# Will this change to a Trainium2 kernel pass its check?

The kernel runs 3 model parts in a row (pythia410, gru, glmedge) on the 8 cores of one Trainium2 chip. It is written with Tile and Bass and kept as a source tree under src/, which a build step joins into one file. The check builds it, runs it in the instruction-level simulator with the race detector on, and compares the outputs with a reference. The source before the change passes.

## The change

~~~diff
--- a/src/common/exchange.py
+++ b/src/common/exchange.py
@@ -11,7 +11,8 @@
         g, (turn, i) = self.pool.eng, divmod(self.k, self.depth)
         self.k += 1
         self.pool.wait(*after)
-        ins = g.remote_dma_broadcast_einops(dst, src, remote_sem=self.arrive[i], local_sem=self.sent[i], **how)
+        g.remote_dma_broadcast_einops(dst, src, remote_sem=self.arrive[i], local_sem=self.sent[i], **how)
+        self.pool.mark(g.nop())
         return (self.arrive[i], 16 * (turn + 1)), (self.sent[i], g.remote_dma_broadcast_local_sem_inc * (turn + 1))
     def settle(self, lane):
         inc = self.pool.eng.remote_dma_broadcast_local_sem_inc
--- a/src/common/lanes.py
+++ b/src/common/lanes.py
@@ -1,7 +1,7 @@
 class Lane:
     def __init__(self, tc, eng, name, lanes):
         self.eng, self.sem, self.n, self.base, self.seen, self.last = eng, tc.alloc_semaphore(f"lane_{name}"), 0, 0, {}, -1
-        self.marks, self.lanes = [], lanes
+        self.marks, self.lanes, self.name = [], lanes, name
         lanes[self.sem.num] = self
     def mark(self, ins):
         at = int(ins.ins.name.split("-")[1])
@@ -20,9 +20,8 @@
                     self.eng.wait_ge(sem, n - base)
                 self.seen[sem.num] = n
 class Lanes:
-    def __init__(self, tc, name=""):
+    def __init__(self, tc):
         nc, lanes = tc.nc, {}
         for k, eng in (("pe", nc.tensor), ("act", nc.scalar), ("dve", nc.vector), ("pool", nc.gpsimd), ("sp", nc.sync)):
-            setattr(self, k, Lane(tc, eng, name + k, lanes))
-        self.all = list(lanes.values())
+            setattr(self, k, Lane(tc, eng, k, lanes))
 
--- a/src/common/sections.py
+++ b/src/common/sections.py
@@ -9,21 +9,24 @@
         for i in list(b.instructions)[before.get(b.name, 0):]:
             for pair in re.findall(r"sym_ap\(([\w/]+)\)|@([\w/]+?)_set", str(i)):
                 for n in names.intersection(pair):
-                    key = n, ENGINES[i.engine]
-                    out[key] = max(out.get(key, 0), int(i.name.split("-")[1]))
+                    last = out.setdefault(n, {})
+                    last[ENGINES[i.engine]] = max(last.get(ENGINES[i.engine], 0), int(i.name.split("-")[1]))
     return out
 def close(lanes, nc, before, tensors):
-    for lane in lanes.all:
+    work = [lanes.pe, lanes.act, lanes.dve, lanes.pool]
+    for lane in work:
         lane.wait((lane.sem, lane.n)) if lane.n > lane.base else None
         lane.mark(lane.eng.nop())
-    last, done = uses(nc, before, tensors), {}
-    for name in ENGINES.values():
-        lane = getattr(lanes, name)
-        done[lane.sem, lane.n - lane.base] = []
-        for t in tensors:
-            if (t.name, name) in last:
-                at = bisect_left(lane.marks, last[t.name, name]) + 1
-                done.setdefault((lane.sem, at), []).append(t[(slice(None),) * len(t.shape)])
+    last = uses(nc, before, tensors)
+    done = {(lane.sem, lane.n - lane.base): [] for lane in work}
+    for t in tensors:
+        used, ap = last.get(t.name, {}), t[(slice(None),) * len(t.shape)]
+        for lane in work:
+            if lane.name in used:
+                done.setdefault((lane.sem, bisect_left(lane.marks, used[lane.name]) + 1), []).append(ap)
+        if set(used) == {"sp"}:
+            done.setdefault((lanes.pool.sem, 1), []).append(ap)
+    for lane in work:
         lane.base, lane.marks = lane.n, []
     return done
 
--- a/src/glmedge/loads.py
+++ b/src/glmedge/loads.py
@@ -6,16 +6,16 @@
                for a, k in enumerate(("cos", "sin")) for r in range(2)]
 def keys(m, stream, i, q):
     src = i["k_past"].rearrange("b o (s j) e -> s (b o) j e", s=P)[:, 4 * q:4 * q + 4]
-    m.kc_in[q] = stream.load(m.kc[:, q % 2], src, m.kc_free[q % 2])
+    m.kc_in[q] = stream.pieces(m.kc[:, q % 2], src, 1, 2, m.kc_free[q % 2])
 def values(m, stream, i):
     src = i["v_past"].rearrange("b o (s j) e -> s (b o) j e", s=P)
     m.vc_in = stream.pieces(m.vc[:], src, 1, 12)
 def kv_weights(m, stream, i):
     m.wkv_in = [x for a, k in enumerate(("w_k", "w_v"))
-                for x in stream.pieces(m.wkv[:, :, a * P:(a + 1) * P], i[k].rearrange("(k p) c -> p k c", p=P), 1, 2)]
+                for x in stream.pieces(m.wkv[:, :, a * P:(a + 1) * P], i[k].rearrange("(k p) c -> p k c", p=P), 1, 4)]
 def q_weights(m, stream, i, half, *free):
     src, c = i["w_q"].rearrange("(k p) c -> p k c", p=P), slice(256 * half, 256 * half + 256)
     m.wq_in += stream.pieces(m.wq[:, :, c], src[:, :, c], 1, 8, *free)
 def out_weights(m, stream, i, *free):
-    m.wo_in = stream.pieces(m.wo[:], i["w_o"].rearrange("(k p) c -> p k c", p=P), 1, 4, *free)
+    m.wo_in = stream.pieces(m.wo[:], i["w_o"].rearrange("(k p) c -> p k c", p=P), 1, 8, *free)
 
--- a/src/glmedge/prepare.py
+++ b/src/glmedge/prepare.py
@@ -26,7 +26,7 @@
 def keys(L, m, k, ring, q):
     pe, lane = L.pe, L.act if q % 2 else L.dve
     bank = ring.take(pe)
-    pe.wait(m.kc_in[q], k.ready)
+    pe.wait(*m.kc_in[q], k.ready)
     out = bank.bf16(BF16, 8, P)
     for i in range(8):
         ins = turn(pe, out[:, i, :], m.kc[:, q % 2, i // 2, i % 2, :], k.ident)
--- a/src/gru/loads.py
+++ b/src/gru/loads.py
@@ -11,6 +11,6 @@
         src = i[k].rearrange("(k p) c -> p k c", p=P)
         setattr(m, w + "_in", [stream.load(getattr(m, w)[:, :, g, :], src[:, :, bass.ds(pid * P + g * 1024, P)]) for g in range(3)])
 def mlp(m, stream, i):
-    m.wo_in, m.wup_in, m.wdn_in = (stream.pieces(w[:], i[k].rearrange("(k p) c -> p k c", p=P), 1, n)
-                                   for w, k, n in ((m.wo, "w_o", 1), (m.wup, "w_mup", 2), (m.wdn, "w_mdown", 2)))
+    m.wup_in, m.wo_in, m.wdn_in = (stream.pieces(w[:], i[k].rearrange("(k p) c -> p k c", p=P), 1, n)
+                                   for w, k, n in ((m.wup, "w_mup", 4), (m.wo, "w_o", 2), (m.wdn, "w_mdown", 4)))
 
--- a/src/main.py
+++ b/src/main.py
@@ -69,8 +69,7 @@
                     getattr(w.X, n).settle(w.L.pool)
                 w.L.pool.wait(*w.hello)
             w.S.settle(w.L.sp)
-            if rows[0] is w.y0d[0]:
-                w.L.sp.wait((w.L.pe.sem, w.L.pe.n))
+            w.L.sp.wait((w.L.pe.sem, w.L.pe.n))
             done |= close(w.L, tc.nc, before, [*tensors, *rows_all])
         done, rows_in = {}, tc.alloc_semaphore(f"rows_in{len(w.rows_in)}")
         w.rows_in.append(rows_in)
--- a/src/pythia410/up.py
+++ b/src/pythia410/up.py
@@ -13,7 +13,5 @@
         act.wait(m.xT_done[c], m.hid_free[c % 2])
         m.hid_in[c] = act.mark(act.eng.activation(m.hid[:, c % 2, h, :], bank.f32(CH), ACT.Gelu_apprx_tanh, bias=m.bup[:, h:h + 1]))
         bank.free = (m.hid_in[c],)
-        if h == 3 and c < 4:
-            table(L, m, k)
         yield 1.0
 
--- a/src/schedule.py
+++ b/src/schedule.py
@@ -67,8 +67,9 @@
     for c in range(5):
         yield from up(w.L, w.p, w.k, w.ring, c)
 def tables(w):
-    table(w.L, w.p, w.k)
-    yield 0.0
+    while True:
+        table(w.L, w.p, w.k)
+        yield 0.0
 def fillers(w):
     while True:
         warm(w.L, w.ring, 2, w.k.ident[:], w.k.wide[:], w.k.rest)
@@ -114,23 +115,20 @@
     yield from output(L, e, k, ring, w.X, w.Q, w.pid, w.y2d)
 def later_loads(w):
     S, p, g, e = w.S, w.p, w.g, w.e
-    S.longest, S.ahead = 512, 8
     loads.down_weights(p, S, w.pi)
     yield 0.0
+    S.longest, S.ahead = 512, 8
+    S.lane.wait(p.land_in[1])
     loads.columns(p, S, w.pi, w.pid)
     g_loads.recurrent(g, S, w.gi, w.pid)
     yield 0.0
-    for q in range(2):
-        e_loads.keys(e, S, w.ei, q)
-    yield 0.0
+    S.ahead = 2
     g_loads.mlp(g, S, w.gi)
     yield 0.0
-    S.ahead = 3
-    for q in range(2, 6):
+    for q in range(6):
         e_loads.keys(e, S, w.ei, q)
         yield 0.0
         if q == 3:
-            S.lane.wait(*p.recv_in[1], g.h_in[1])
             e_loads.kv_weights(e, S, w.ei)
             e_loads.values(e, S, w.ei)
             yield 0.0
@@ -141,11 +139,11 @@
     e_loads.out_weights(e, S, w.ei, p.xT_done[4])
     yield 0.0
 ORDER = (
-    ("NPNPN FF N TP FF FF UU BB UU O LL BBBB T X",
-     "FF L O BBBB UU B FF UUX LT BFBBFBBBBBB",
-     "F O C BB F BBBB C T X G FF GG UU C BBBB M UU B KK LL BFBBFBBFGBFGGBBB 0",
-     "F C BB F BBBB C X O BBBB 0 G FF GG UU KK C BBBB L UU B 0 BFB0BFB0BFGBFGGBBB",
-     "L F C BB F BBBB C 0 BBBB 0 G FF GG UU C BBBB LLL UU B 1 BFBBFEBBFGB1FGGEBFBBF L"),
+    ("L NPNPN FF N TP FF FF UU BB UU A O L BBBB T X",
+     "FF O BBBB UU B FF UUX LLL A BFBBFBBBBBBT",
+     "F O C BB F BBBB C X UU FF C T UU BBBB G B GG A KK LLL BFBBFBBFGBFGGBBB",),
+    ("0 F C BB F BBBB C 0 M BBBB X O UU FF C UU KK BBBB G B GG A L 0 BFB0BFB0BFGBFGGBBB",),
+    ("LL F C BB F BBBB C 0 BBBB 0 UU FF C UU 1 BBBB G B GG A LL BFBBFEBBFGB1FGGEBFBBF",),
     ("C BB EEE BB 2 BB 1 BB C 1 G GG E 1 BB K E BB K E 2 BB E E BBBB C 1 2 E G GG B 2 E BB",),
     ("BB 2 E 3 BB E BBE B 3 3 E E 3 E 3 2 EEE",),
     ("CCC",),
@@ -154,7 +152,7 @@
 def parts(w):
     chains = dict(P=prepares(w), N=norms(w.L, w.p, w.k, w.ring), F=fronts(w), U=ups(w), X=spreads(w), B=backs(w), C=close(w), T=late_sends(w), O=others(w), G=gru_steps(w), W=fillers(w), A=tables(w),
                   M=g_prepare.mlp(w.L, w.g, w.v, w.ring), K=glm_keys(w), E=glm(w), L=later_loads(w))
-    rows = (w.y0d[0:3], 512), ([w.y0d[3], *w.y1d[0:2]], 512), ([w.y1d[2], w.y2d], 4096), ([w.y0d[4]], 4096), ([w.y1d[3]], 4096)
+    rows = ([w.y0d[0]], 512), ([w.y0d[1]], 512), ([w.y0d[2], w.y1d[0]], 512), ([w.y0d[3], w.y1d[1]], 512), ([w.y1d[2], w.y2d], 4096), ([w.y0d[4]], 4096), ([w.y1d[3]], 4096)
     chains |= {str(n): gru_rows(w, n) for n in range(len(GROUPS))}
     begin(w)
     for lines, done in zip(ORDER, rows, strict=True):
~~~

## Review

The diff's hunks rewrite close in src/common/sections.py and make the sp wait before its call in src/main.py unconditional. How does src/main.py build the sections, and which waits surround close and the allocation of the row semaphore?

~~~text
$ cat -n src/main.py | sed -n '25,104p'
25	    nc = tc.nc
26	    w = SimpleNamespace(L=None, rows_in=[])
27	    w.pi, w.gi, w.ei = ({n.removeprefix(c): a for n, a in ins.items() if n.startswith(c)} for c in (p_config.N, g_config.N, e_config.N))
28	    w.rows_of = {}
29	    w.y0d = [block(nc, w, 0, outs[0][256 * c:256 * c + 256, :]) for c in range(5)]
30	    w.y1d = [block(nc, w, 1, outs[1][64 * a:64 * b, :]) for a, b in g_config.GROUPS]
31	    w.y2d = block(nc, w, 2, outs[2][:, :])
32	    base = -(-nc.sbuf_base // 32) * 32
33	    with nc.sbuf_tensor("arena", [P, SIZE // 2], BF16), ExitStack() as stack:
34	        A = Arena(nc, base)
35	        fixed, at = A.table("k", consts.table() + vector_table(), 0)
36	        w.k = SimpleNamespace(**fixed)
37	        w.p, _, at = p_plan.place(A, at)
38	        w.g, at = g_plan.place(A, at)
39	        w.e, at = e_plan.place(A, at)
40	        print("arena end", at, "of", SIZE)
41	        banks = all_banks(nc, stack)
42	        w.ring, w.g.bank = Ring(banks[0:7]), banks[7]
43	        tensors = [r.t for r in banks] + [t for m in (w.k, w.p, w.g, w.e) for t in vars(m).values() if hasattr(t, "manual_sbuf_range")]
44	        store(tc, w, schedule.parts(w), tensors)
45	def block(nc, w, n, dst):
46	    d = nc.dram_tensor(f"rows_{len(w.rows_of)}_of_{n}", list(dst.shape), BF16)
47	    w.rows_of[d.name] = dst
48	    return d
49	def start(tc, w):
50	    w.L = L = Lanes(tc)
51	    w.S, w.Q = Stream(tc, L.sp, "w", 16), Stream(tc, L.act, "v", 12)
52	    w.X = SimpleNamespace(**{n: Channel(tc, L, n, d) for n, d in CHANNELS.items()}, first=ToFirst(tc, L, "first", len(schedule.ORDER), ("y0", "y1", "y1b", "y2")))
53	    w.v = Vectors(w.k)
54	    schedule.first_loads(w)
55	    w.pid = tc.nc.partition_id()
56	    w.hello = hello(tc, L)
57	    consts.make(L, w.k)
58	def store(tc, w, parts, tensors):
59	    rows_all, more = (*w.y0d, *w.y1d, w.y2d), True
60	    while more:
61	        done, before = {}, lengths(tc.nc)
62	        with tc.tile_critical(done=done):
63	            if w.L is None:
64	                start(tc, w)
65	            rows, longest = next(parts)
66	            more = rows[-1] is not w.y1d[-1]
67	            if not more:
68	                for n in CHANNELS:
69	                    getattr(w.X, n).settle(w.L.pool)
70	                w.L.pool.wait(*w.hello)
71	            w.S.settle(w.L.sp)
72	            if rows[0] is w.y0d[0]:
73	                w.L.sp.wait((w.L.pe.sem, w.L.pe.n))
74	            done |= close(w.L, tc.nc, before, [*tensors, *rows_all])
75	        done, rows_in = {}, tc.alloc_semaphore(f"rows_in{len(w.rows_in)}")
76	        w.rows_in.append(rows_in)
77	        with tc.tile_critical(done=done):
78	            w.L.sp.wait(*w.p.rows_sent, *w.g.rows_sent, *w.e.y2_sent)
79	            w.Q.settle(w.L.sp)
80	            w.X.first.settle()
81	            sp = w.L.sp.eng
82	            sp.clobber_nop([sp.lower_ap(d[:, :]) for d in rows])
83	            sp.nop().then_inc(rows_in, 1)
84	            done[rows_in, 1] = [d[:, :] for d in rows]
85	        with tc.If(w.pid == 0):
86	            for n, d in enumerate(rows):
87	                queue = tc.nc.sync if more or n % 2 == 0 else tc.nc.scalar
88	                queue.dma_start(out=w.rows_of[d.name], in_=d[:, :], max_dma_last_dim=longest)
~~~

src/main.py lines 60-88 show two tile_critical sections per rows entry, S.settle on w.L.sp before close, and Lanes built once in start. How do mark, wait and their base and seen values in src/common/lanes.py treat a lane such as sp that the change no longer closes?

~~~text
$ cat -n src/common/lanes.py | sed -n '1,30p'
1	class Lane:
2	    def __init__(self, tc, eng, name, lanes):
3	        self.eng, self.sem, self.n, self.base, self.seen, self.last = eng, tc.alloc_semaphore(f"lane_{name}"), 0, 0, {}, -1
4	        self.marks, self.lanes = [], lanes
5	        lanes[self.sem.num] = self
6	    def mark(self, ins):
7	        at = int(ins.ins.name.split("-")[1])
8	        if at <= self.last:
9	            raise ValueError(f"{ins.ins.name} is marked behind I-{self.last}")
10	        self.last = at
11	        ins.then_inc(self.sem, 1)
12	        self.n += 1
13	        self.marks.append(at)
14	        return self.sem, self.n
15	    def wait(self, *marks):
16	        for sem, n in filter(None, marks):
17	            if self.seen.get(sem.num, 0) < n:
18	                base = self.lanes[sem.num].base if sem.num in self.lanes else 0
19	                if n > base:
20	                    self.eng.wait_ge(sem, n - base)
21	                self.seen[sem.num] = n
22	class Lanes:
23	    def __init__(self, tc, name=""):
24	        nc, lanes = tc.nc, {}
25	        for k, eng in (("pe", nc.tensor), ("act", nc.scalar), ("dve", nc.vector), ("pool", nc.gpsimd), ("sp", nc.sync)):
26	            setattr(self, k, Lane(tc, eng, name + k, lanes))
27	        self.all = list(lanes.values())
~~~

The diff adds sections and reorders later_loads and ORDER. What does src/schedule.py show about the chains for A, O, T and X?

~~~text
$ cat -n src/schedule.py | sed -n '20,99p'
20	    p, S, Q = w.p, w.S, w.Q
21	    loads.angles(p, S, w.pi)
22	    loads.vectors(p, S, w.pi, 0)
23	    loads.biases(p, S, w.pi)
24	    loads.first_tokens(p, Q, w.pi)
25	    loads.qkv_weights(p, Q, w.pi)
26	def begin(w):
27	    L, S, Q, k, p, ring = w.L, w.S, w.Q, w.k, w.p, w.ring
28	    loads.own_tokens(p, S, w.pi, w.pid)
29	    loads.up_weights(p, S, w.pi)
30	    loads.vectors(p, S, w.pi, 1)
31	    table(L, p, k)
32	    p.warmed = warm(L, ring, 3, p.xin[:, 1, 0:128], p.xin[:, 1, 0:512], *p.x_in[1])
33	    norm(L, p, k, 0)
34	    prepare.angles(L, p, k, ring)
35	    consts.rest(L, k)
36	    first(L, p, k, ring, 0)
37	    prepare.zeros(L, p, k)
38	def prepares(w):
39	    L, k, p, ring = w.L, w.k, w.p, w.ring
40	    prepare.qkv(L, p, k, ring)
41	    yield 0.0
42	    prepare.constants(L, p, k)
43	    yield 0.0
44	    prepare.up(L, p, ring)
45	    yield 0.0
46	def others(w):
47	    L, k, v, g, e = w.L, w.k, w.v, w.g, w.e
48	    g_loads.vectors(v, w.S, w.gi, w.pid)
49	    e_loads.vectors(v, w.S, w.ei)
50	    yield 0.0
51	    e_prepare.tables(L, e)
52	    e_loads.angles(e, w.S, w.ei)
53	    yield 0.0
54	    v.turn(L, w.ring.take(L.pe), k.ident, k.ready)
55	    yield from g_prepare.state(L, g, v, k, w.ring)
56	    yield from e_prepare.rotation(L, e, k)
57	def fronts(w):
58	    L, p, k, ring = w.L, w.p, w.k, w.ring
59	    for c in range(5):
60	        yield from qkv(L, p, k, ring, c)
61	        for t in (2 * c, 2 * c + 1):
62	            yield from attend.peaks(L, p, k, ring, t)
63	def spreads(w):
64	    for c in range(1, 5):
65	        yield from spread(w.L, w.p, c)
66	def ups(w):
67	    for c in range(5):
68	        yield from up(w.L, w.p, w.k, w.ring, c)
69	def tables(w):
70	    table(w.L, w.p, w.k)
71	    yield 0.0
72	def fillers(w):
73	    while True:
74	        warm(w.L, w.ring, 2, w.k.ident[:], w.k.wide[:], w.k.rest)
75	        yield 0.5
76	def backs(w):
77	    L, p, k, ring = w.L, w.p, w.k, w.ring
78	    for c in range(5):
79	        for stage in (attend.shift, attend.weights, attend.mix):
80	            for t in (2 * c, 2 * c + 1):
81	                yield from stage(L, p, k, ring, t)
82	        yield from attend.turn_mix(L, p, k, ring, c)
83	        yield from down(L, p, ring, w.X, c)
84	def late_sends(w):
85	    for c in range(1, 5):
86	        send(w.p, w.X, c, w.p.land_in.get(c - 1), *(w.p.recv_in[0] if c == 4 else ()))
87	        yield 0.0
88	def close(w):
89	    for c in range(5):
90	        yield from total(w.L, w.p, w.k, w.ring, w.X, w.Q, c, w.y0d)
91	def gru_steps(w):
92	    for s in range(8):
93	        yield from steps.drive(w.L, w.g, w.p.xg, w.p.xg_in, s)
94	        yield from steps.step(w.L, w.g, w.v, w.X, s)
95	def gru_rows(w, n):
96	    L, g, k, ring = w.L, w.g, w.k, w.ring
97	    yield from g_mlp.project(L, g, w.v, ring, w.X, w.p.odd, *GROUPS[n])
98	    yield from g_mlp.center(L, g, k, ring, *GROUPS[n])
99	    yield from g_mlp.widen(L, g, k, ring, w.X, *GROUPS[n])
~~~

Lines 6-21 of src/common/lanes.py subtract a lane's base in wait and advance seen; sp keeps base at its old value once close skips it. Lines 20-99 of src/schedule.py show the chains for A, O, T and X, with table once in begin. Hazards so far: the sp omission, the dropped q == 3 wait, the early mlp loads. What do the remaining chains, old ORDER and parts show?

~~~text
$ cat -n src/schedule.py | sed -n '100,179p'
100	    yield from g_mlp.narrow(L, g, k, ring, w.X, w.Q, w.y1d[n], *GROUPS[n])
101	    if n == 0:
102	        yield from g_mlp.first(L, g, k, ring, w.X, w.e.yg[:])
103	def glm_keys(w):
104	    for q in range(6):
105	        yield from e_prepare.keys(w.L, w.e, w.k, w.ring, q)
106	def glm(w):
107	    L, e, k, ring = w.L, w.e, w.k, w.ring
108	    yield from e_project.rms(L, e, w.v, k, ring, w.pid, w.g.yg_in)
109	    yield from e_project.project(L, e, ring)
110	    yield from e_project.rotate(L, e, k, ring)
111	    yield from e_attend.scores(L, e, k, ring)
112	    yield from e_attend.soft(L, e, k, ring)
113	    yield from e_attend.mix(L, e, ring, w.X)
114	    yield from output(L, e, k, ring, w.X, w.Q, w.pid, w.y2d)
115	def later_loads(w):
116	    S, p, g, e = w.S, w.p, w.g, w.e
117	    S.longest, S.ahead = 512, 8
118	    loads.down_weights(p, S, w.pi)
119	    yield 0.0
120	    loads.columns(p, S, w.pi, w.pid)
121	    g_loads.recurrent(g, S, w.gi, w.pid)
122	    yield 0.0
123	    for q in range(2):
124	        e_loads.keys(e, S, w.ei, q)
125	    yield 0.0
126	    g_loads.mlp(g, S, w.gi)
127	    yield 0.0
128	    S.ahead = 3
129	    for q in range(2, 6):
130	        e_loads.keys(e, S, w.ei, q)
131	        yield 0.0
132	        if q == 3:
133	            S.lane.wait(*p.recv_in[1], g.h_in[1])
134	            e_loads.kv_weights(e, S, w.ei)
135	            e_loads.values(e, S, w.ei)
136	            yield 0.0
137	            e_loads.q_weights(e, S, w.ei, 0, *p.xT_in[4], p.xT_done[3])
138	            yield 0.0
139	    e_loads.q_weights(e, S, w.ei, 1)
140	    yield 0.0
141	    e_loads.out_weights(e, S, w.ei, p.xT_done[4])
142	    yield 0.0
143	ORDER = (
144	    ("NPNPN FF N TP FF FF UU BB UU O LL BBBB T X",
145	     "FF L O BBBB UU B FF UUX LT BFBBFBBBBBB",
146	     "F O C BB F BBBB C T X G FF GG UU C BBBB M UU B KK LL BFBBFBBFGBFGGBBB 0",
147	     "F C BB F BBBB C X O BBBB 0 G FF GG UU KK C BBBB L UU B 0 BFB0BFB0BFGBFGGBBB",
148	     "L F C BB F BBBB C 0 BBBB 0 G FF GG UU C BBBB LLL UU B 1 BFBBFEBBFGB1FGGEBFBBF L"),
149	    ("C BB EEE BB 2 BB 1 BB C 1 G GG E 1 BB K E BB K E 2 BB E E BBBB C 1 2 E G GG B 2 E BB",),
150	    ("BB 2 E 3 BB E BBE B 3 3 E E 3 E 3 2 EEE",),
151	    ("CCC",),
152	    ("3 W",),
153	)
154	def parts(w):
155	    chains = dict(P=prepares(w), N=norms(w.L, w.p, w.k, w.ring), F=fronts(w), U=ups(w), X=spreads(w), B=backs(w), C=close(w), T=late_sends(w), O=others(w), G=gru_steps(w), W=fillers(w), A=tables(w),
156	                  M=g_prepare.mlp(w.L, w.g, w.v, w.ring), K=glm_keys(w), E=glm(w), L=later_loads(w))
157	    rows = (w.y0d[0:3], 512), ([w.y0d[3], *w.y1d[0:2]], 512), ([w.y1d[2], w.y2d], 4096), ([w.y0d[4]], 4096), ([w.y1d[3]], 4096)
158	    chains |= {str(n): gru_rows(w, n) for n in range(len(GROUPS))}
159	    begin(w)
160	    for lines, done in zip(ORDER, rows, strict=True):
161	        play(chains, *lines)
162	        yield done
~~~

The diff drops the wait on p.recv_in[1] and g.h_in[1] and adds one on p.land_in[1]. In which plan files are the tiles placed, and which lines of src name recv_in, land_in and h_in?

~~~text
$ grep -rnE 'recv_in|land_in|\bh_in|def place|A\.table\(|sp\.mark|lane\.mark\(' src
src/main.py:35:        fixed, at = A.table("k", consts.table() + vector_table(), 0)
src/gru/mlp.py:8:    pe.wait(m.h_in[s1], *m.wo_in)
src/gru/plan.py:12:def place(arena, at):
src/gru/plan.py:15:    m.bank_free, m.sent, m.state_in, m.th_free, m.h_in = None, [None] * 2, None, None, {}
src/gru/steps.py:13:    pe.wait(m.h_in[s], *m.wbk_in)
src/gru/steps.py:36:    m.h_in[s + 1], m.sent[s % 2] = X.state.gather(m.hT[:, s + 1], m.mine[:, s % 2, :], "R p t -> S p R t", out)
src/gru/prepare.py:19:    m.h_in[0] = dve.mark(dve.eng.tensor_copy(m.hT[:, 0], out[:, 0:8, :]))
src/gru/prepare.py:20:    bank.free = (m.h_in[0],)
src/schedule.py:86:        send(w.p, w.X, c, w.p.land_in.get(c - 1), *(w.p.recv_in[0] if c == 4 else ()))
src/schedule.py:133:            S.lane.wait(*p.recv_in[1], g.h_in[1])
src/common/arena.py:7:    def place(self, name, shape, dtype, at, life):
src/common/sections.py:18:        lane.mark(lane.eng.nop())
src/common/fold.py:12:        marks += [lane.mark(ins)] if js else []
src/pythia410/down.py:5:    m.recv_in[c] = [None] * 2
src/pythia410/down.py:22:                m.recv_in[c][j], m.part_sent[j] = X.part.swap(m.recv[:, :, ts], m.part[:, :, ts], "R p S t -> S p R t", m.part_in[c], m.xg_in.get(2 * c - 2 + j))
src/pythia410/total.py:11:        pe.wait(m.recv_in[c][j])
src/pythia410/plan.py:16:def place(arena, at):
src/pythia410/plan.py:23:    m.xh_in, m.xh_done, m.x_in, m.xs_in, m.land_in, m.xT_in, m.xT_done, m.vec_in = {}, {}, {}, {}, {}, {0: [None] * 2}, {}, {}
src/pythia410/plan.py:26:    m.part_in, m.part_sent, m.mix_in, m.recv_in, m.y_read, m.rows_sent, m.xg_in = {}, [None] * 2, {}, {}, None, (), {}
src/pythia410/ln.py:51:    m.land_in[c], _ = X.xhat.gather(m.land[:, c % 3], m.xs[:, c - 1], "R p k t -> S p R k t", m.xs_in[c], *after)
src/pythia410/ln.py:54:    dve.wait(m.land_in[c], m.xT_done.get(c - 2))
src/build.py:181:    def place(name):
src/glmedge/project.py:14:    m.h_in = dve.mark(ins)
src/glmedge/project.py:28:        pe.wait(m.h_in, *(m.wkv_in if c > 3 else m.wq_in))
src/glmedge/plan.py:13:def place(arena, at):
src/glmedge/prepare.py:36:    m.kT_in.append(lane.mark((lane.eng.copy if q % 2 else lane.eng.tensor_copy)(dst, out)))
~~~

Lines 115-142 of src/schedule.py show later_loads; the grep placed land_in at src/pythia410/ln.py:51 and plans in three plan.py files. A further hazard follows from lanes.py: sp no longer signals close, so its waits may meet a reset. How does Tile treat done semaphores?

~~~text
$ grep -rnE 'tile_critical|done_sem|clear_sem|sem_clear|done=' docs
(library or docs, not printed)
~~~

The done values of each first section come from close in src/common/sections.py, whose one call in src/main.py, at line 74, was read. Which old waits ran on each lane?

~~~text
$ cat -n src/common/sections.py | sed -n '1,34p'
1	import re
2	from bisect import bisect_left
3	from src.common.names import ENGINES
4	def lengths(nc):
5	    return {b.name: len(b.instructions) for b in nc.m.functions[0].blocks}
6	def uses(nc, before, tensors):
7	    out, names = {}, {t.name for t in tensors}
8	    for b in nc.m.functions[0].blocks:
9	        for i in list(b.instructions)[before.get(b.name, 0):]:
10	            for pair in re.findall(r"sym_ap\(([\w/]+)\)|@([\w/]+?)_set", str(i)):
11	                for n in names.intersection(pair):
12	                    key = n, ENGINES[i.engine]
13	                    out[key] = max(out.get(key, 0), int(i.name.split("-")[1]))
14	    return out
15	def close(lanes, nc, before, tensors):
16	    for lane in lanes.all:
17	        lane.wait((lane.sem, lane.n)) if lane.n > lane.base else None
18	        lane.mark(lane.eng.nop())
19	    last, done = uses(nc, before, tensors), {}
20	    for name in ENGINES.values():
21	        lane = getattr(lanes, name)
22	        done[lane.sem, lane.n - lane.base] = []
23	        for t in tensors:
24	            if (t.name, name) in last:
25	                at = bisect_left(lane.marks, last[t.name, name]) + 1
26	                done.setdefault((lane.sem, at), []).append(t[(slice(None),) * len(t.shape)])
27	        lane.base, lane.marks = lane.n, []
28	    return done
~~~

Lines 15-28 of src/common/sections.py show every lane, sp included, once marked a closing nop that done listed. The grep in docs pointed to docs/trainium-docs/programming-models/02-tile.md lines 118-173. What does Tile do at entry with done and a listed semaphore while sp still waits on it?

~~~text
$ cat -n docs/trainium-docs/programming-models/02-tile.md | sed -n '134,175p'
(library or docs, not printed)
~~~

02-tile.md says at lines 147 and 157 that the values in done start at the section's entry, and that Tile raises each wait_ge of the body itself on a listed semaphore by what that semaphore had reached before the section. The ORDER hunk moves U ahead of FF in three of its lines, and the up.py hunk drops table from up. Which lines of src/pythia410/qkv.py read xT?

~~~text
$ grep -rnE . src/pythia410/qkv.py
1:from src.common.names import ALU, BF16, P
2:from src.common.pe import chain, turn
3:from src.pythia410.config import KT
4:from src.pythia410.rope import rope
5:def qkv(L, m, k, ring, c):
6:    pe, act, dve = L.pe, L.act, L.dve
7:    add, ready = dve.eng.tensor_tensor, []
8:    for j in range(2):
9:        t = 2 * c + j
10:        bank = ring.take(pe)
11:        pe.wait(m.xT_in[c][j], *m.wqkv_ready)
12:        a = pe.mark(chain(pe, bank.f32(3, P), [(m.xT[c % 2][:, i, j * P:(j + 1) * P], m.wqkv[:, :, i, :]) for i in range(KT)]))
13:        s = bank.f32(6, 64)
14:        dve.wait(a, m.qb_free[j], m.bqkv_in)
15:        r = dve.mark(add(m.fr[:, j], s[:, 0:4, 0:16], m.bqkv[:, 0:4, 0:16], op=ALU.add))
16:        q = dve.mark(add(m.qb[:, j, :, 16:64], s[:, 0:4, 16:64], m.bqkv[:, 0:4, 16:64], op=ALU.add))
17:        m.v_in[t] = dve.mark(add(m.va[:, t, :, 0:64], s[:, 4:6, :], m.bqkv[:, 4:6, :], op=ALU.add))
18:        bank.free = (m.v_in[t],)
19:        ready.append((q, rope(L.pool, m, t, j, r)))
20:        yield 1.5
21:    for j in range(2):
22:        t = 2 * c + j
23:        bank = ring.take(pe)
24:        pe.wait(*ready[j])
25:        tq, ts = bank.bf16(BF16, 2, P), slice(t * P, (t + 1) * P)
26:        for i in range(2):
27:            ins = turn(pe, tq[:, i, :], m.qb[:, j, 2 * i:2 * i + 2, :].rearrange("p h e -> p (h e)"), k.ident)
28:        m.qb_free[j] = b = pe.mark(ins)
29:        act.wait(b, m.zeros_in)
30:        dve.wait(b, m.zeros_in)
31:        m.qk_in[t] = (act.mark(act.eng.copy(m.qk[0:64, 0:4:2, ts], tq[0:64])), dve.mark(dve.eng.tensor_copy(m.qk[64:P, 1:4:2, ts], tq[64:P])))
32:        bank.free = m.qk_in[t]
33:        yield 0.13
~~~

Lines 11-19 of src/pythia410/qkv.py read xT and call rope in the first two steps of a chunk; lines 21-33 wait for ready and read qb, never xT, so U ahead of FF leaves that read in place. The kc, vc, wkv, wo and wup tiles remain open. Where do the plan tables place them and which tiles share those bytes?

~~~text
$ grep -rnE '(^|["'"'"' (])(kc|vc|wkv|wq|wo|wup|wdn|recv|land|hT|xT|wqkv|wbk|part|xg|xs|xin|mine)["'"'"' =:]|life' src
src/main.py:21:CHANNELS = dict(xhat=5, part=4, odd=4, state=2, x1=2, hid=2, yg=1, mix=1)
src/gru/plan.py:6:    return [("win", (P, KT, 3, P), BF16), ("wbk", (P, KT, 3, P), BF16), ("wo", (P, KT, P), BF16), ("wup", (P, KT, 2 * P), BF16),
src/gru/plan.py:7:            ("wdn", (P, 2 * KT, P), BF16), ("bh", (P, 2), F32), ("h0", (B, 9, P), BF16), ("hT", (P, STEPS + 1, KT, B), BF16),
src/gru/plan.py:8:            ("th", (P, 2 * B), F32), ("mine", (P, 2, B), BF16), *gates, ("bup", (P, 2), F32),
src/gru/loads.py:10:    for w, k in (("win", "w_in"), ("wbk", "w_back")):
src/common/arena.py:7:    def place(self, name, shape, dtype, at, life):
src/common/arena.py:12:            if at < hi and lo < at + size and first <= life[1] and life[0] <= last:
src/common/arena.py:14:        self.regions.append((name, at, at + size, life))
src/common/arena.py:18:    def table(self, prefix, rows, at, life=(0, 9)):
src/common/arena.py:21:            out[name] = self.place(f"{prefix}_{name}", shape, dtype, at, own[0] if own else life)
src/pythia410/plan.py:5:    return [("land", (P, 3, CORES, KT, 32), BF16, (0, 3)), ("xT1", (P, KT, CH), BF16, (0, 3)), ("xT0", (P, KT, CH), BF16), ("wqkv", (P, 3, KT, P), BF16), ("wup", (P, KT, 512), BF16)]
src/pythia410/plan.py:10:            ("wdn", (P, 4, D), BF16), ("wo", (P, D), BF16), ("qk", (P, 4, T), BF16), ("va", (P, NT, 2, 65), BF16),
src/pythia410/plan.py:11:            ("mx", (P, 2, 2, 4), F32), ("idle", (P, 1), F32), ("nm", (P, 2, 2), BF16), ("xs", (P, CHUNKS - 1, KT, 32), BF16, (0, 4)), ("pT", (P, 4, NT, P), BF16, (1, 5)), ("rc", (P, 2, 2), F32),
src/pythia410/plan.py:13:            ("part", (P, CORES, CH), BF16, (1, 5)), ("recv", (P, CORES, CH), BF16),
src/pythia410/plan.py:15:            ("xg", (P, CORES, 512), BF16)]
src/pythia410/plan.py:19:    b["csr"] = arena.place("p_csr", (NT, 2, 1024), BF16, at=arena.at("p_part"), life=(0, 0))
src/pythia410/plan.py:20:    b["xin"] = arena.place("p_xin", (P, 3, D), BF16, at=arena.at("p_pT"), life=(0, 0))
src/build.py:121:            mine = bound(body) | {x.arg for x in args}
src/build.py:122:            mine -= {g for x in ast.walk(n) if isinstance(x, ast.Global) for g in x.names}
src/build.py:133:            mine = {x.id for g in n.generators for x in ast.walk(g.target) if isinstance(x, ast.Name)}
src/glmedge/plan.py:6:    return [("wkv", (P, KT, 256), BF16), ("kT", (P, B, 2, P), BF16), ("vc", (P, B, 2, P), BF16), ("kc", (P, 2, 4, 2, P), BF16, (0, 3)), ("csb", (P, 2), BF16),
src/glmedge/plan.py:20:    t["wq"] = arena.place("e_wq", (P, KT, 512), BF16, arena.at("p_land"), (4, 9))
src/glmedge/plan.py:21:    t["wo"] = arena.place("e_wo", (P, KT, 256), BF16, arena.at("p_wup"), (5, 9))
~~~

The plan lines start wq at the address of p_land (life 0-3) and the wo of glmedge at that of p_wup; wkv, vc and kc stay to be placed. ORDER shows another hazard: chain 0 now steps twice before M. Which stages of src/gru read what g_prepare.mlp makes, how many yields precede them, and who reads wo_in, wup_in and wdn_in?

~~~text
$ grep -rnE 'yield|wup|bup|wdn|wo_in|m\.wo\b|arena\.|def (mlp|project|center|widen|narrow|first|place)|GROUPS =|w_up|_ready' src/gru
src/gru/config.py:3:GROUPS = ((0, 1), (1, 3), (3, 6), (6, 8))
src/gru/mlp.py:5:def project(L, m, v, ring, X, odd, s0, s1):
src/gru/mlp.py:8:    pe.wait(m.h_in[s1], *m.wo_in)
src/gru/mlp.py:9:    done = pe.mark(chain(pe, bank.f32(s1 - s0, B), [(m.wo[:, i, :], m.hT[:, s0 + 1:s1 + 1, i, :]) for i in range(KT)]))
src/gru/mlp.py:18:    yield 8 * (0.004 + n * 0.00047)
src/gru/mlp.py:19:def center(L, m, k, ring, s0, s1):
src/gru/mlp.py:32:    yield 8 * (0.004 + n * 0.00047)
src/gru/mlp.py:33:def widen(L, m, k, ring, X, s0, s1):
src/gru/mlp.py:36:    pe.wait(*m.c_in, *m.wup_ready)
src/gru/mlp.py:39:        ins = chain(pe, out[:, u, :], [(m.wup[:, i, u * P:(u + 1) * P], m.cc[:, i, 0:n]) for i in range(KT)])
src/gru/mlp.py:41:    yield 16 * (0.004 + n * 0.00047)
src/gru/mlp.py:43:    root, r = yield from inverse_root(L, k, ring, [m.sq[:, i, :] for i in range(KT)], n, EPS, m.rs)
src/gru/mlp.py:51:        ins = act.eng.activation(m.hid[:, u * n:u * n + n], out[:, u, :], ACT.Relu, bias=m.bup[:, u:u + 1])
src/gru/mlp.py:57:    yield n * 0.0022
src/gru/mlp.py:58:def narrow(L, m, k, ring, X, Q, y1d, s0, s1):
src/gru/mlp.py:63:    pe.wait(m.x1_in[s0], k.ready, *m.wdn_in)
src/gru/mlp.py:69:        a = pe.mark(chain(pe, out[j], [(hg[:, i // 2, i % 2 * n + at:i % 2 * n + at + rows], m.wdn[:, i, :]) for i in range(2 * KT)], first=False, last=(j == 0)))
src/gru/mlp.py:78:    yield len(blocks) * 16 * 0.066
src/gru/mlp.py:79:def first(L, m, k, ring, X, yg):
src/gru/mlp.py:89:    yield 0.07
src/gru/plan.py:6:    return [("win", (P, KT, 3, P), BF16), ("wbk", (P, KT, 3, P), BF16), ("wo", (P, KT, P), BF16), ("wup", (P, KT, 2 * P), BF16),
src/gru/plan.py:7:            ("wdn", (P, 2 * KT, P), BF16), ("bh", (P, 2), F32), ("h0", (B, 9, P), BF16), ("hT", (P, STEPS + 1, KT, B), BF16),
src/gru/plan.py:8:            ("th", (P, 2 * B), F32), ("mine", (P, 2, B), BF16), *gates, ("bup", (P, 2), F32),
src/gru/plan.py:12:def place(arena, at):
src/gru/plan.py:13:    t, end = arena.table("g", table(), at)
src/gru/steps.py:9:    yield 0.8
src/gru/steps.py:18:    yield 0.8
src/gru/steps.py:37:    yield 0.0
src/gru/prepare.py:21:    yield 0.6
src/gru/prepare.py:22:def mlp(L, m, v, ring):
src/gru/prepare.py:25:    pe.wait(v.ready, *m.wup_in)
src/gru/prepare.py:28:        ins = chain(pe, out[:, u:u + 1], [(m.wup[:, i, u * P:(u + 1) * P], v.bf16("g_b_m", i)) for i in range(KT)])
src/gru/prepare.py:31:    bank.free = (dve.mark(dve.eng.tensor_tensor(m.bup[:], out, v.f32("g_b_mup", 0, 2), op=ALU.add)),)
src/gru/prepare.py:32:    m.wup_ready = fold(L, [m.wup[:, j, :] for j in range(KT)], v.f32("g_g_m", 0, KT), a, v.ready)
src/gru/prepare.py:33:    yield 0.5
src/gru/loads.py:13:def mlp(m, stream, i):
src/gru/loads.py:14:    m.wo_in, m.wup_in, m.wdn_in = (stream.pieces(w[:], i[k].rearrange("(k p) c -> p k c", p=P), 1, n)
src/gru/loads.py:15:                                   for w, k, n in ((m.wo, "w_o", 1), (m.wup, "w_mup", 2), (m.wdn, "w_mdown", 2)))
~~~

src/gru/mlp.py yields once in project and once in center before widen reads wup_ready at line 36, so M after two steps of 0 is in time. A further hazard: close waits for its own lane before marking a nop, exchange.py now does not. May a nop's increment overtake the pool instructions behind the rope marks of qkv.py line 19?

~~~text
$ grep -rnE 'nop.{0,160}(sequencer|overtak|in order|out of order|earlier|still run|drain|does not wait|in flight|pipeline)|(sequencer|overtak|earlier|in flight|does not wait).{0,160}nop' docs
(library or docs, not printed)
~~~

The docs grep pointed to docs/trainium-docs/memories/02-psum.md lines 212-214: a nop is handled by the sequencer, which waits for dispatch and not for completion, so its increment can come first unless strict ordering is forced. That answers yes in principle. Does the check report the pool lane's count as reachable by increments that nothing orders?

## Verdict

1. exchange.py now marks a pool nop on lane_pool after its remote_dma_broadcast_einops, with no wait for the pool lane's own count. 2. Before, close (sections.py:16-18) waited for lane.n on its own lane, then marked its nop. lanes.py:6-14 gives each mark the next count, so a wait for n is sound where increments arrive in order. 3. qkv.py:19 takes rope's result on L.pool and line 24 makes PE wait for it. 02-psum.md says that a nop may signal while earlier engine work still runs, unless strict ordering is forced. A send behind rope work can thus raise lane_pool before rope's last increment; that PE wait can be met by the nop instead. pool.wait(*after) covers the marks that callers pass, such as land_in and recv_in in schedule.py:86; no line read orders a new rope before the nop. 4. Closed: qkv.py:11-12 reads xT only in the first two steps of a chunk; M precedes the third step of chain 0, which reads wup_ready (mlp.py:36); wq keeps its wait on xT_in[4] and xT_done[3]; lanes.py subtracts a lane's base, and Tile raises the body's own wait_ge on a listed semaphore by what it had reached before the section, so sp's waits on listed lanes fit. 5. Open: the bytes of wkv, vc and kc after the dropped wait, the ToFirst semaphores over seven entries of ORDER, stream throttling, the value for tiles used by sp alone, and whether the broadcast itself drains the pool engine. 6. The risk that weighs most is the unguarded nop: likely a semaphore race on lane_pool.

Forecast: semaphore race.

## The check

~~~text
tile_stack_pythia410_gru_glmedge.py: 40 modules, 1404 lines
E   concourse.bass_interp.WorkerRaceCondition: Worker process crashed during simulation: 1 (exit code 1), 2 (exit code 1), 3 (exit code 1), 4 (exit code 1), 5 (exit code 1), 6 (exit code 1), 7 (exit code 1), 8 (exit code 1)
E   Worker 1 raised bass_rust.SemaphoreRace: Pool (I-467) increments semaphore 104:lane_pool from 13 to 14 and is not ordered after PE (I-538)'s wait for it >= 13, which can be met by Pool (I-449) (incremented it to 13) and also by this update: on hardware the wait may pass after either.
E   (The other workers' errors are in this exception's `raised`, and on stderr.)
1 failed
~~~

## Finding the cause

The check named Pool I-467 raising lane_pool from 13 to 14 beside PE I-538's wait for 13, so the pool lane's count is reachable by an unordered increment. What are the exact lines of src/common/exchange.py around the send, and is there another place where it marks the pool lane?

~~~text
$ cat -n src/common/exchange.py | sed -n '1,60p'
1	class Channel:
2	    def __init__(self, tc, lanes, name, depth=2):
3	        self.pool, self.depth, self.k = lanes.pool, depth, 0
4	        self.arrive = [tc.alloc_semaphore(f"{name}_arrive{i}") for i in range(depth)]
5	        self.sent = [tc.alloc_semaphore(f"{name}_sent{i}") for i in range(depth)]
6	    def gather(self, dst, src, pattern, *after):
7	        return self._send(dst, src, dict(repeat=pattern), after)
8	    def swap(self, dst, src, pattern, *after):
9	        return self._send(dst, src, dict(rearrange=pattern), after)
10	    def _send(self, dst, src, how, after):
11	        g, (turn, i) = self.pool.eng, divmod(self.k, self.depth)
12	        self.k += 1
13	        self.pool.wait(*after)
14	        g.remote_dma_broadcast_einops(dst, src, remote_sem=self.arrive[i], local_sem=self.sent[i], **how)
15	        self.pool.mark(g.nop())
16	        return (self.arrive[i], 16 * (turn + 1)), (self.sent[i], g.remote_dma_broadcast_local_sem_inc * (turn + 1))
17	    def settle(self, lane):
18	        inc = self.pool.eng.remote_dma_broadcast_local_sem_inc
19	        for i in range(min(self.k, self.depth)):
20	            turns = (self.k - i - 1) // self.depth + 1
21	            lane.wait((self.sent[i], inc * turns), (self.arrive[i], 16 * turns))
22	def hello(tc, lanes):
23	    heard, told = tc.alloc_semaphore("hello"), tc.alloc_semaphore("hello_told")
24	    ins = lanes.pool.eng.remote_sem_update_broadcast(heard, told)
25	    return (heard, ins.ins.remote_sem_inc()), (told, ins.ins.local_sem_inc())
~~~

Line 15 of src/common/exchange.py is the one mark in that file, in the shared _send, and no line there waits for the pool lane's own count. What does check.log print about I-449, I-467 and I-538, and do the other workers report the same lane?

~~~text
$ grep -rnE 'I-449|I-467|I-538|SemaphoreRace|DataRace|RaceCondition|warn' check.log
30:bass_rust.SemaphoreRace: Pool (I-467) increments semaphore 104:lane_pool from 13 to 14 and is not ordered after PE (I-538)'s wait for it >= 13, which can be met by Pool (I-449) (incremented it to 13) and also by this update: on hardware the wait may pass after either.
44:bass_rust.SemaphoreRace: Pool (I-467) increments semaphore 104:lane_pool from 13 to 14 and is not ordered after PE (I-538)'s wait for it >= 13, which can be met by Pool (I-449) (incremented it to 13) and also by this update: on hardware the wait may pass after either.
58:bass_rust.SemaphoreRace: Pool (I-467) increments semaphore 104:lane_pool from 13 to 14 and is not ordered after PE (I-538)'s wait for it >= 13, which can be met by Pool (I-449) (incremented it to 13) and also by this update: on hardware the wait may pass after either.
72:bass_rust.SemaphoreRace: Pool (I-467) increments semaphore 104:lane_pool from 13 to 14 and is not ordered after PE (I-538)'s wait for it >= 13, which can be met by Pool (I-449) (incremented it to 13) and also by this update: on hardware the wait may pass after either.
86:bass_rust.SemaphoreRace: Pool (I-467) increments semaphore 104:lane_pool from 13 to 14 and is not ordered after PE (I-538)'s wait for it >= 13, which can be met by Pool (I-449) (incremented it to 13) and also by this update: on hardware the wait may pass after either.
100:bass_rust.SemaphoreRace: Pool (I-467) increments semaphore 104:lane_pool from 13 to 14 and is not ordered after PE (I-538)'s wait for it >= 13, which can be met by Pool (I-449) (incremented it to 13) and also by this update: on hardware the wait may pass after either.
114:bass_rust.SemaphoreRace: Pool (I-467) increments semaphore 104:lane_pool from 13 to 14 and is not ordered after PE (I-538)'s wait for it >= 13, which can be met by Pool (I-449) (incremented it to 13) and also by this update: on hardware the wait may pass after either.
128:bass_rust.SemaphoreRace: Pool (I-467) increments semaphore 104:lane_pool from 13 to 14 and is not ordered after PE (I-538)'s wait for it >= 13, which can be met by Pool (I-449) (incremented it to 13) and also by this update: on hardware the wait may pass after either.
142:E   concourse.bass_interp.WorkerRaceCondition: Worker process crashed during simulation: 1 (exit code 1), 2 (exit code 1), 3 (exit code 1), 4 (exit code 1), 5 (exit code 1), 6 (exit code 1), 7 (exit code 1), 8 (exit code 1)
143:E   Worker 1 raised bass_rust.SemaphoreRace: Pool (I-467) increments semaphore 104:lane_pool from 13 to 14 and is not ordered after PE (I-538)'s wait for it >= 13, which can be met by Pool (I-449) (incremented it to 13) and also by this update: on hardware the wait may pass after either.
~~~

The send in src/common/exchange.py is marked without a wait for the pool lane, while close waits first. Which other places in src mark or increment through a nop, so that the same gap could stand elsewhere?

~~~text
$ grep -rnE 'nop\(|pool\.mark|pool\.wait' src
src/main.py:70:                w.L.pool.wait(*w.hello)
src/main.py:81:            sp.clobber_nop([sp.lower_ap(d[:, :]) for d in rows])
src/main.py:82:            sp.nop().then_inc(rows_in, 1)
src/common/sections.py:19:        lane.mark(lane.eng.nop())
src/common/consts.py:7:    pool.wait(pool.mark(g.memset(k.ident[:], 0.0)))
src/common/consts.py:10:    k.ready = pool.mark(g.memset(k.ones[:], 1.0))
src/common/consts.py:14:    a = pool.mark(g.memset(k.mask[:], 0.0)), pool.mark(g.memset(k.wide[:], 0.0))
src/common/consts.py:16:    pool.wait(*a)
src/common/consts.py:19:    k.rest = pool.mark(ins)
src/common/exchange.py:13:        self.pool.wait(*after)
src/common/exchange.py:15:        self.pool.mark(g.nop())
src/common/norms.py:6:    pool.wait(k.ready, a)
src/common/norms.py:7:    return pool.mark(pool.eng.tensor_tensor(col, col, k.power[0:n, :], op=ALU.pow))
src/common/point.py:14:        self.pool.wait(*after)
src/pythia410/rope.py:6:    pool.wait(ready, m.cs_in)
src/pythia410/rope.py:9:    x = pool.mark(ins)
src/pythia410/rope.py:10:    pool.wait(x)
src/pythia410/rope.py:12:    return pool.mark(g.tensor_tensor(m.qb[:, j, :, 8:16], m.m4[:, j, 2], m.m4[:, j, 3], op=ALU.add))
src/pythia410/prepare.py:13:    m.ones_in = L.pool.mark(L.pool.eng.memset(m.va[:, :, :, 64:65], 1.0))
src/glmedge/prepare.py:6:    a = [pool.mark(g.memset(m.swap[:], 0.0)), pool.mark(g.memset(m.one[:], 1.0)), pool.mark(g.memset(m.csb[:, 0:1], 1.0))]
src/glmedge/prepare.py:7:    m.cs_clear = pool.mark(g.memset(m.csb[:, 1:2], 0.0))
src/glmedge/prepare.py:8:    pool.wait(*a, m.cs_clear)
src/glmedge/prepare.py:10:    m.swap_in = pool.mark(g.affine_select(m.swap[:, :, 1], m.swap[:, :, 1], pattern=[[-2, 64]], compare_op=ALU.not_equal, fill=1.0, base=0, channel_multiplier=1))
src/glmedge/prepare.py:11:    pool.wait(m.swap_in)
src/glmedge/prepare.py:12:    pool.wait(pool.mark(g.memset(m.sel[:], 1.0)))
src/glmedge/prepare.py:13:    pool.wait(pool.mark(g.affine_select(m.sel[:], m.sel[:], pattern=[[-G, B]], compare_op=ALU.is_ge, fill=0.0, base=0, channel_multiplier=1)))
src/glmedge/prepare.py:14:    m.sel_in = pool.mark(g.affine_select(m.sel[:], m.sel[:], pattern=[[G, B]], compare_op=ALU.is_ge, fill=0.0, base=G - 1, channel_multiplier=-1))
src/glmedge/prepare.py:15:    pool.wait(m.sel_in)
~~~

check.log prints the same SemaphoreRace on nine lines, with Pool I-467, Pool I-449 and PE I-538, and the grep shows rope marks at src/pythia410/rope.py:9 and 12 and two sites that mark a nop: sections.py:19, which waits for its lane first, and exchange.py:15, which does not. Does the kernel pass once exchange.py waits for the pool lane as close does?

The message names lane_pool: Pool I-449 raises it to 13, PE I-538 waits for 13, and Pool I-467 raises it from 13 to 14 without being ordered after that wait. I-467 is likely the nop that the change put behind the broadcast at src/common/exchange.py:15, and I-449 likely the last rope mark (src/pythia410/rope.py:12), for which PE waits at src/pythia410/qkv.py:24. By 02-psum.md a nop is handled by the sequencer and, unless strict ordering is forced, can signal before earlier pool work has finished, so on hardware the nop's increment may be the one that brings the count to 13 while the marked instruction still runs. close avoids this at src/common/sections.py by waiting for lane.n before its nop; _send has no such wait.

~~~diff
--- a/src/common/exchange.py
+++ b/src/common/exchange.py
@@ -12,6 +12,7 @@
         self.k += 1
         self.pool.wait(*after)
         g.remote_dma_broadcast_einops(dst, src, remote_sem=self.arrive[i], local_sem=self.sent[i], **how)
+        self.pool.wait((self.pool.sem, self.pool.n))
         self.pool.mark(g.nop())
         return (self.arrive[i], 16 * (turn + 1)), (self.sent[i], g.remote_dma_broadcast_local_sem_inc * (turn + 1))
     def settle(self, lane):
~~~

The semaphore race on lane_pool should go, since each nop then follows the arrival of every earlier pool mark. The kernel will likely pass; what stays unproved is the bytes of the early loads, the per-section ToFirst counts and the done values for tiles used by sp alone.

~~~text
tile_stack_pythia410_gru_glmedge.py: 40 modules, 1405 lines
Relative error of output 0 in the simulator: 3.566e-03
Relative error of output 1 in the simulator: 4.822e-03
Relative error of output 2 in the simulator: 5.893e-03
1 passed
~~~

## Why

The change made _send in src/common/exchange.py mark a nop on lane_pool behind its broadcast, with no wait for that lane's own count. By docs/trainium-docs/memories/02-psum.md, unless strict ordering is forced, a nop can signal while earlier work, already dispatched, is unfinished. The check raised SemaphoreRace: PE I-538's wait for 13 can be met by Pool I-449's increment and also by Pool I-467's, which is not ordered after that wait. The message names no source lines; that I-467 is this nop and I-449 a rope mark is likely. With only a pool wait for (pool.sem, pool.n) added before the nop, the check passed. To carry away: in these runs, _send's nop marked on lane_pool without a wait for the lane's earlier marks failed, and behind that wait it held, as close's pool nop did.

Read before the verdict: src/main.py:25-104, src/common/lanes.py:1-30, src/schedule.py:20-99, src/schedule.py:100-179, src/common/sections.py:1-34, docs/trainium-docs/programming-models/02-tile.md:134-175.
